# Will this change to a Trainium2 kernel pass its check?

The kernel runs 3 model parts in a row (w2v, aftf, olmo1) on the 8 cores of one Trainium2 chip. It is written with Tile and Bass and kept as a source tree under src/, which a build step joins into one file. The check builds it, runs it in the instruction-level simulator with the race detector on, and compares the outputs with a reference. The source before the change passes.

## The change

~~~diff
--- a/src/aftf/mix.py
+++ b/src/aftf/mix.py
@@ -10,13 +10,13 @@
     for k in range(8):
         step = nc.tensor.matmul(ps, lhsT=a[w][:, k, :], rhs=x[:, k], start=k == 0 and bias_row is None, stop=k == 7)
     return ps, s.pe.tick(step)
-def flip(K, s, bank, src, dst, ready):
-    nc, ps = K.nc, K.A.half(bank)
+def flip(K, s, ps, src, dst, ready):
+    nc = K.nc
     s.pe.wait(ready)
     for r in range(4):
         step = nc.tensor.transpose(ps[:, 128 * r : 128 * r + 128], src[:, 128 * r : 128 * r + 128], K.A["ident"][:, :])
     s.dve.wait(s.pe.tick(step))
-    return s.dve.tick(nc.vector.tensor_copy(dst[:, :, :], ps[:, 0:512].rearrange("p (r f) -> p r f", r=4)))
+    return s.dve.tick(nc.vector.tensor_copy(dst[:, :, :], ps.rearrange("p (r f) -> p r f", r=4)))
 def weigh(K, s, bank, src, ready):
     nc = K.nc
     s.pe.wait(ready)
@@ -37,15 +37,15 @@
         v, full = project(K, s, 1, "wv2")
         s.dve.wait(full, heavy)
         both = s.dve.tick(nc.vector.scalar_tensor_tensor(out=hvT[:, :], in0=v, scalar=vec[:, BV : BV + 1], in1=heT[:, :], op0=ALU.add, op1=ALU.mult))
-        he = flip(K, s, 4, heT, heN, heavy)
+        he = flip(K, s, a.half(3)[:, 0:512], heT, heN, heavy)
         q, full = project(K, s, 2, "wq2")
         s.act.wait(full)
         gate = s.act.tick(nc.scalar.activation(out=sig[:, :], in_=q, func=ACTF.Sigmoid, bias=vec[:, BQ : BQ + 1], scale=1.0))
-        hv = flip(K, s, 5, hvT, hvN, both)
-        s.dve.wait(weigh(K, s, 6, heN, he))
-        part = s.dve.tick(nc.vector.reciprocal(rden[:, :], a.bank(6)))
-        s.dve.wait(weigh(K, s, 7, hvN, hv), part)
-        part = s.dve.tick(nc.vector.tensor_tensor(out=rden[:, :], in0=rden[:, :], in1=a.bank(7), op=ALU.mult))
+        hv = flip(K, s, a.half(0)[:, 0:512], hvT, hvN, both)
+        s.dve.wait(weigh(K, s, 4, heN, he))
+        part = s.dve.tick(nc.vector.reciprocal(rden[:, :], a.bank(4)))
+        s.dve.wait(weigh(K, s, 5, hvN, hv), part)
+        part = s.dve.tick(nc.vector.tensor_tensor(out=rden[:, :], in0=rden[:, :], in1=a.bank(5), op=ALU.mult))
         s.dve.wait(part, gate)
         dst = a["mix2_s"][:, :, :].rearrange("p s (h i) -> p h s i", h=2)
         for h in range(2):
@@ -53,6 +53,6 @@
             step = nc.vector.tensor_tensor(out=dst[:, h], in0=two(rden), in1=two(sig), op=ALU.mult)
         s.dve.tick(step)
         s.last(s.pe, a["x1_d"], a["wk2"], a["wv2"], a["wq2"], a["bkrow"], a["ones"], a["ident"], a["nearT"])
-        s.last(s.dve, heT, hvT, sig, heN, hvN, rden, a["mix2_s"], vec, m, *a.pair)
+        s.last(s.dve, heT, hvT, sig, heN, hvN, rden, a["mix2_s"], vec, m, *a.pair[0:3])
         s.last(s.act, heT, sig, vec, m, a.pair[1])
 
--- a/src/aftf/near.py
+++ b/src/aftf/near.py
@@ -13,7 +13,7 @@
             s.pool.wait(ready)
             masked.append(s.pool.tick(nc.gpsimd.affine_select(out=diag, in_=diag, pattern=[[-1, 128]], compare_op=ALU.is_ge, fill=0.0, base=0, channel_multiplier=1)))
         for r in range(4):
-            ps = a.half(6 + r % 2)
+            ps = a.half(4 + r % 2)
             s.pe.wait(*masked, *emptied[r - 2 : r - 1])
             for t in range(r, 4):
                 step = nc.tensor.transpose(ps[:, 128 * t : 128 * t + 128], pos[:, t, 128 * r : 128 * r + 128], a["ident"][:, :])
@@ -21,5 +21,5 @@
             emptied.append(s.dve.tick(nc.vector.tensor_copy(nearT[:, r, 128 * r : 512], ps[:, 128 * r : 512])))
         s.last(s.pe, pos, a["ident"])
         s.last(s.act, m)
-        s.last(s.dve, nearT, a.pair[3])
+        s.last(s.dve, nearT, a.pair[2])
 
--- a/src/common/mlp.py
+++ b/src/common/mlp.py
@@ -3,41 +3,56 @@
 def chunks(T):
     n = 8 if 8 * T <= 512 else 4
     return [(r, n) for r in range(0, 8, n)]
-def up(K, p, tiles=range(4)):
-    nc, a = K.nc, K.A
-    h, w, hid, T = a[p.hd], a[p.wup], a[p.hid], p.T
-    steps = [(j, r0, nr) for j in tiles for r0, nr in chunks(T)]
-    used = a.pair[0 : (min(len(steps), 4) + 1) // 2]
-    with section(K, "up_" + p.hid) as s:
-        gelus = []
-        for i, (j, r0, nr) in enumerate(steps):
-            ps = a.bank(i % 4)[:, 0 : nr * T]
-            s.pe.wait(*gelus[i - 4 : i - 3])
+class Banks:
+    def __init__(self, K, s):
+        self.K, self.s, self.i, self.emptied = K, s, 0, []
+    def take(self, n):
+        self.s.pe.wait(*self.emptied[-2:-1] if self.i > 1 else ())
+        self.i += 1
+        return self.K.A.bank(6 + (self.i - 1) % 2)[:, 0:n]
+    def give(self, mark):
+        self.emptied.append(mark)
+        return mark
+def up(K, s, p, banks, tiles):
+    nc, a, T = K.nc, K.A, p.T
+    h, w, hid = a[p.hd], a[p.wup], a[p.hid]
+    for j in tiles:
+        for r0, nr in chunks(T):
+            ps = banks.take(nr * T)
             for k in range(8):
                 cols = h[:, r0 : r0 + nr, T * k : T * k + T]
                 mm = nc.tensor.matmul(ps, lhsT=w[:, k, 128 * j : 128 * j + 128], rhs=cols, start=k == 0, stop=k == 7)
             s.act.wait(s.pe.tick(mm))
-            b = a[p.vec][:, p.bup + j : p.bup + j + 1]
-            gelus.append(s.act.tick(nc.scalar.activation(out=hid[:, j, r0 * T : r0 * T + nr * T], in_=ps, func=ACTF.Gelu_apprx_tanh, bias=b)))
-        s.last(s.pe, h, w)
-        s.last(s.act, hid, a[p.vec], *used)
-def down(K, p, tiles=range(8)):
-    nc, a = K.nc, K.A
-    w, hid, out, T = a[p.wdn], a[p.hid], a[p.ps], p.T
-    steps = [(j, r0, nr) for j in tiles for r0, nr in chunks(T)]
-    used = a.pair[2 : 2 + (min(len(steps), 4) + 1) // 2]
-    with section(K, "down_" + p.hid) as s:
-        emptied = []
-        for i, (j, r0, nr) in enumerate(steps):
-            ps = a.bank(4 + i % 4)[:, 0 : nr * T]
-            s.pe.wait(*emptied[i - 4 : i - 3])
+            b, out = a[p.vec][:, p.bup + j : p.bup + j + 1], hid[:, j, r0 * T : r0 * T + nr * T]
+            banks.give(s.act.tick(nc.scalar.activation(out=out, in_=ps, func=ACTF.Gelu_apprx_tanh, bias=b)))
+            yield
+def down(K, s, p, banks, tiles):
+    nc, a, T = K.nc, K.A, p.T
+    w, hid, out = a[p.wdn], a[p.hid], a[p.ps]
+    s.pe.wait(*banks.emptied[-1:])
+    for j in tiles:
+        for r0, nr in chunks(T):
+            ps = banks.take(nr * T)
             for k in range(4):
                 mm = nc.tensor.matmul(ps, lhsT=w[:, k, 128 * j : 128 * j + 128], rhs=hid[:, k, r0 * T : r0 * T + nr * T], start=k == 0, stop=k == 3)
-            e, copy = ((s.dve, nc.vector.tensor_copy), (s.act, nc.scalar.copy))[i % 2]
+            e, copy = ((s.dve, nc.vector.tensor_copy), (s.act, nc.scalar.copy))[banks.i % 2]
             e.wait(s.pe.tick(mm))
-            dst, src = out[:, r0 : r0 + nr, T * j : T * j + T], ps.rearrange("p (s t) -> p s t", t=T)
-            emptied.append(e.tick(copy(dst, src)))
-        s.last(s.pe, w, hid)
-        for e in (s.dve, s.act):
-            s.last(e, out, *used)
+            banks.give(e.tick(copy(out[:, r0 : r0 + nr, T * j : T * j + T], ps.rearrange("p (s t) -> p s t", t=T))))
+            yield
+def run(K, p, ups=(), downs=(), beside=None, loads=()):
+    a = K.A
+    with section(K, f"mlp_{p.hid}_{len(ups)}{len(downs)}") as s:
+        banks, other = Banks(K, s), beside and beside(K, s)
+        for n, steps in ((2, up(K, s, p, banks, ups)), (1, down(K, s, p, banks, downs))):
+            for i, _ in enumerate(steps):
+                if banks.i == 1:
+                    K.stream.put(K, s, loads, (s.pe, 1))
+                for _ in range(n if other else 0):
+                    other.step()
+        if other:
+            other.close()
+        s.last(s.pe, *([a[p.hd], a[p.wup]] if ups else []), *([a[p.wdn]] if downs else []), a[p.hid])
+        s.last(s.act, a[p.hid], *([a[p.vec]] if ups else []), a.pair[3], *([a[p.ps]] if downs else []))
+        if downs:
+            s.last(s.dve, a[p.ps], a.pair[3])
 
--- a/src/common/section.py
+++ b/src/common/section.py
@@ -16,7 +16,8 @@
                 self.engine.wait_ge(clock.sem, n)
 class Section:
     def __init__(self, nc, sems, done):
-        self.done, self.at_end = done, []
+        self.done, self.at_end, self.loads = done, [], {}
+        self.sp = Clock(nc.sync, None)
         self.clocks = [Clock(getattr(nc, e), s) for e, s in zip(ENGINES, sems)]
         self.pe, self.act, self.dve, self.pool = self.clocks
     def free(self, mark, *tensors):
--- a/src/common/stream.py
+++ b/src/common/stream.py
@@ -1,20 +1,23 @@
-from src.common.section import whole
+from src.common.section import section, whole
 RING = 4
 class Stream:
     def __init__(self, tc):
         self.ring = [tc.alloc_semaphore(f"load{i}") for i in range(RING)]
         self.turn = 0
+    def put(self, K, s, loads, *marks):
+        s.sp.wait(*marks)
+        for tensor, dst, src in loads:
+            sem = self.ring[self.turn % RING]
+            n = s.loads.get(sem.num, 0)
+            if self.turn >= RING:
+                K.nc.sync.wait_ge(sem, n)
+            s.loads[sem.num] = n + 16
+            K.nc.sync.dma_start(out=dst, in_=src).then_inc(sem, 16)
+            s.done.setdefault((sem, n + 16), []).append(whole(tensor))
+            self.turn += 1
     def issue(self, K, name, loads):
-        done, count = {}, [0] * RING
-        with K.tc.tile_critical(name="load_" + name, done=done):
-            for tensor, dst, src in loads:
-                i = self.turn % RING
-                if self.turn >= RING:
-                    K.nc.sync.wait_ge(self.ring[i], count[i])
-                count[i] += 16
-                K.nc.sync.dma_start(out=dst, in_=src).then_inc(self.ring[i], 16)
-                done.setdefault((self.ring[i], count[i]), []).append(whole(tensor))
-                self.turn += 1
+        with section(K, "load_" + name) as s:
+            self.put(K, s, loads)
 def folded(K, name, src, k=8):
     t = K.A[name]
     return t, whole(t), K.ins[src][:, :].rearrange("(p k) n -> p k n", k=k)
--- a/src/olmo1/plan.py
+++ b/src/olmo1/plan.py
@@ -3,8 +3,8 @@
 GATE_AT = (0, 46, 86, 70)
 DOWN_AT = (26, 34, 181, 143)
 PLAN = {
-    **{f"gate{i}": (GATE_AT[i] * KB, (128, 2, 8, 256), BF16, (6, 6, 12, 13)[i], 16) for i in range(4)},
-    **{f"upw{i}": (GATE_AT[i] * KB + 8 * KB, (128, 2, 8, 256), BF16, (6, 6, 12, 13)[i], 16) for i in range(4)},
+    **{f"gate{i}": (GATE_AT[i] * KB, (128, 2, 8, 256), BF16, (8, 9, 12, 13)[i], 16) for i in range(4)},
+    **{f"upw{i}": (GATE_AT[i] * KB + 8 * KB, (128, 2, 8, 256), BF16, (8, 9, 12, 13)[i], 16) for i in range(4)},
     **{f"dn{i}": (DOWN_AT[i] * KB, (128, 8, 2, 256), BF16, (15, 15, 14, 14)[i], 17) for i in range(4)},
     "z3_s": (67 * KB, (128, 16, 32), BF16, 15, 16),
     "z3_d": (135 * KB, (128, 8, 512), BF16, 15, 16),
--- a/src/schedule.py
+++ b/src/schedule.py
@@ -26,58 +26,52 @@
     load_(K, "first", load.first(K))
     load.vectors(K)
     consts.make(K)
-    load_(K, "second", load.second(K) + aftf_load.early(K))
-    load.biases(K)
-    aftf_load.vectors(K)
-    olmo1_load.vectors(K)
     with exchange.round_of(K, 8, "h0_d0", "h0_d1", "mixA_d", "mixB_d", "hA_d", "hB_d", "pA_d", "x1_d"):
+        w2v_enter.run(K, 0)
+        load.cast(K)
         for b in range(2):
-            w2v_enter.run(K, b)
             project.columns(K, w2v_enter.COLUMNS[b])
-            exchange.gather(K, a[f"h0_d{b}"][:, :, :], a[f"h0_s{b}"][:, :, :].rearrange("p k t -> p (k t)"))
+            gather_rows(K, f"h0_d{b}", f"h0_s{b}")
+            if b == 0:
+                w2v_enter.run(K, 1)
+        qkv.run(K, 0)
+        qkv.run(K, 1, load.second(K) + aftf_load.early(K))
+        load.biases(K)
         load.residual(K)
-        qkv.run(K, 0)
-        qkv.run(K, 1)
         attend.run(K, w2v.A, (0, 1))
-        exchange.scatter(K, a["mixA_d"][:, :, :], a["mixA_s"][:, :, :])
-        attend.run(K, w2v.B, (0,))
+        scatter(K, "mixA_d", "mixA_s")
+        aftf_load.vectors(K)
+        olmo1_load.vectors(K)
         aftf_load.biases(K)
         project.run(K, A)
         project.columns(K, A)
-        exchange.gather(K, a["hA_d"][:, :, :], a["hA_s"][:, :, :].rearrange("p k t -> p (k t)"))
-        attend.run(K, w2v.B, (1,))
-        exchange.scatter(K, a["mixB_d"][:, :, :], a["mixB_s"][:, :, :])
-        mlp.up(K, A)
-        load_(K, "olmo1_0", olmo1_load.gate_up(K, 0) + olmo1_load.gate_up(K, 1))
-        mlp.down(K, A)
-        exchange.scatter(K, a["pA_d"][:, :, :], a["pA_s"][:, :, :])
+        gather_rows(K, "hA_d", "hA_s")
+        mlp.run(K, A, range(4), range(8), beside=lambda K, s: attend.Attend(K, s, w2v.B, (0, 1)))
+        scatter(K, "pA_d", "pA_s")
+        scatter(K, "mixB_d", "mixB_s")
+        near.run(K)
         project.run(K, B)
+        finish.run(K, A)
+        load_(K, "aftf_late", aftf_load.late(K) + olmo1_load.gate_up(K, 0))
+        enter.run(K, a["yA"])
         project.columns(K, B)
-        exchange.gather(K, a["hB_d"][:, :, :], a["hB_s"][:, :, :].rearrange("p k t -> p (k t)"))
-        near.run(K)
-        load_(K, "aftf_late", aftf_load.late(K))
-        finish.run(K, A)
-        enter.run(K, a["yA"])
-        mlp.up(K, B, (0, 1))
+        gather_rows(K, "hB_d", "hB_s")
         project.columns(K, aftf_groups.ENTER)
-        exchange.gather(K, a["x1_d"][:, :, :], a["x1_s"][:, :, :].rearrange("p k t -> p (k t)"))
-    mlp.up(K, B, (2, 3))
+        gather_rows(K, "x1_d", "x1_s")
+    mlp.run(K, B, range(4), loads=olmo1_load.gate_up(K, 1))
     with exchange.round_of(K, 5, "y0_root", "mix2_d", "h2_d", "p2_d", "pB_d"):
+        mix.run(K)
+        scatter(K, "mix2_d", "mix2_s")
         stores.send_stripes(K, a["y0_root"], w2v.A.stripes, a["yA"])
-        mlp.down(K, B, (0, 1))
-        mix.run(K)
-        exchange.scatter(K, a["mix2_d"][:, :, :], a["mix2_s"][:, :, :])
-        mlp.down(K, B, (2, 3, 4))
+        mlp.run(K, B, downs=(0, 1, 2, 3, 4))
         project.run(K, C)
-        mlp.down(K, B, (5, 6))
+        mlp.run(K, B, downs=(5, 6))
         project.columns(K, C)
-        exchange.gather(K, a["h2_d"][:, :, :], a["h2_s"][:, :, :].rearrange("p k t -> p (k t)"))
-        mlp.down(K, B, (7,))
-        exchange.scatter(K, a["pB_d"][:, :, :], a["pB_s"][:, :, :])
-        load_(K, "olmo1_2", olmo1_load.gate_up(K, 2) + olmo1_load.gate_up(K, 3))
-        mlp.up(K, C)
-        mlp.down(K, C)
-        exchange.scatter(K, a["p2_d"][:, :, :], a["p2_s"][:, :, :])
+        gather_rows(K, "h2_d", "h2_s")
+        mlp.run(K, B, downs=(7,))
+        scatter(K, "pB_d", "pB_s")
+        mlp.run(K, C, range(4), range(8), loads=olmo1_load.gate_up(K, 2) + olmo1_load.gate_up(K, 3))
+        scatter(K, "p2_d", "p2_s")
     with exchange.round_of(K, 3, "y0_root", "y1_root", "z3_d"):
         finish.run(K, B)
         load_(K, "olmo1_4", olmo1_load.down(K, 0) + olmo1_load.down(K, 1) + olmo1_load.down(K, 2) + olmo1_load.down(K, 3))
@@ -89,7 +83,7 @@
         stores.send_stripes(K, a["y1_root"], ((0, 1), (256, 1)), a["y2"])
     down.selector(K)
     with exchange.round_of(K, 6, "res3", "hid3_d0", "hid3_d1", "hid3_d2", "hid3_d3", "y2_root"):
-        exchange.scatter(K, a["res3"][:, :, :], a["y2c"][:, :, :])
+        scatter(K, "res3", "y2c")
         for q in range(4):
             gateup.quarter(K, q)
             exchange.gather(K, a[f"hid3_d{q}"][:, :, :], a[f"hid3_s{q}"][:, :, :].rearrange("p j t -> p (j t)"))
@@ -98,4 +92,8 @@
         down.run(K)
         stores.send_columns(K, a["y2_root"], a["y3"])
     stores.store(K, 2, a["y2_root"])
+def gather_rows(K, dst, src):
+    exchange.gather(K, K.A[dst][:, :, :], K.A[src][:, :, :].rearrange("p k t -> p (k t)"))
+def scatter(K, dst, src):
+    exchange.scatter(K, K.A[dst][:, :, :], K.A[src][:, :, :])
 
--- a/src/w2v/attend.py
+++ b/src/w2v/attend.py
@@ -10,25 +10,32 @@
         stop = min(end, (q // 256 + 1) * 256)
         yield q - g.spans[b][0], q // 256, q % 256 // 32, (stop - q) // 32
         q = stop
-def run(K, g, blocks):
-    a, todo = K.A, [u for b in blocks for u in units(g, b)]
-    n = len(todo)
-    ends = {sum(u[0] <= b for u in todo): b for b in blocks}
-    with section(K, f"attend{g.name}{blocks[0]}") as s:
-        exps, scaled, flipped, copied = [], [], [], []
-        for i in range(n + 5):
-            if i < n:
-                exps.append(weigh(K, s, g, todo[i], i, exps[i - 2 : i - 1], flipped[i - 4 : i - 3]))
-            if 0 <= i - 1 < n:
-                scaled.append(scale(K, s, i - 1, exps[i - 1]))
-            if 0 <= i - 3 < n:
-                flipped.append(flip(K, s, i - 3, scaled[i - 3], copied[i - 5 : i - 4]))
-            if 0 <= i - 4 < n:
-                copied.append(copy(K, s, todo[i - 4], i - 4, flipped[i - 4]))
-            if i - 4 in ends:
-                mix(K, s, g, ends[i - 4], copied[i - 6 : i - 4])
+class Attend:
+    def __init__(self, K, s, g, blocks):
+        self.K, self.s, self.g, self.blocks, self.i = K, s, g, blocks, 0
+        self.todo = [u for b in blocks for u in units(g, b)]
+        self.ends = {sum(u[0] <= b for u in self.todo): b for b in blocks}
+        self.exps, self.scaled, self.flipped, self.copied, self.mixed = [], [], [], [], []
+    def step(self):
+        K, s, g, i, n, copied = self.K, self.s, self.g, self.i, len(self.todo), self.copied
+        if i < n:
+            self.exps.append(weigh(K, s, g, self.todo[i], i, self.exps[i - 2 : i - 1], self.flipped[i - 4 : i - 3]))
+        if 0 <= i - 1 < n:
+            self.scaled.append(scale(K, s, i - 1, self.exps[i - 1]))
+        if 0 <= i - 4 < n:
+            copied.append(copy(K, s, self.todo[i - 4], i - 4, self.flipped[i - 4]))
+        if 0 <= i - 3 < n:
+            self.flipped.append(flip(K, s, i - 3, self.scaled[i - 3], copied[-1:]))
+        if i - 4 in self.ends:
+            self.mixed.append(mix(K, s, g, self.ends[i - 4], copied[i - 6 : i - 4], self.mixed[-1:]))
+        self.i += 1
+        return self.i < n + 5
+    def close(self):
+        while self.step():
+            pass
+        s, g, a, blocks = self.s, self.g, self.K.A, self.blocks
         s.last(s.pe, a["q" + g.name], a["kT"], a["v"], a["ident"], *(a[f"p{i}"] for i in range(4)), *(a[f"pT{2 * b + e}"] for b in blocks for e in range(2)))
-        s.last(s.dve, a[f"mix{g.name}_s"], a["att1"], a.pair[2], a.pair[3])
+        s.last(s.dve, a[f"mix{g.name}_s"], a["att1"], a.pair[2])
         s.last(s.act, a.pair[0], a.pair[1], a.pair[2])
 def weigh(K, s, g, unit, i, pair_free, p_free):
     nc, a = K.nc, K.A
@@ -52,7 +59,7 @@
     s.dve.wait(s.dve.tick(nc.vector.reciprocal(st[:, 2:3], st[:, 1:2])))
     return s.dve.tick(nc.vector.tensor_scalar(out=p[:, :], in0=p[:, :], scalar1=st[:, 2:3], scalar2=None, op0=ALU.mult))
 def flip(K, s, i, ready, bank_free):
-    nc, p, ps = K.nc, K.A[f"p{i % 4}"], K.A.half(4 + i % 2)
+    nc, p, ps = K.nc, K.A[f"p{i % 4}"], K.A.half(4)
     s.pe.wait(ready, *bank_free)
     for r in range(5):
         step = nc.tensor.transpose(ps[:, 128 * r : 128 * r + 128], p[:, 128 * r : 128 * r + 128], K.A["ident"][:, :])
@@ -60,17 +67,17 @@
 def copy(K, s, unit, i, ready):
     nc, a = K.nc, K.A
     b, e, _, c = unit
-    cols = a.half(4 + i % 2)[:, 0:640].rearrange("p (r t) -> p r t", r=5)
+    cols = a.half(4)[:, 0:640].rearrange("p (r t) -> p r t", r=5)
     clock, put = (s.dve, nc.vector.tensor_copy) if i % 4 == 3 else (s.act, nc.scalar.copy)
     clock.wait(ready)
     if e is None:
         put(a[f"pT{2 * b}"][:, :, c : c + 64], cols[:, :, 0:64])
         return clock.tick(put(a[f"pT{2 * b + 1}"][:, :, c : c + 64], cols[:, :, 64:128]))
     return clock.tick(put(a[f"pT{2 * b + e}"][:, :, c : c + 128], cols))
-def mix(K, s, g, b, ready):
+def mix(K, s, g, b, ready, bank_free):
     nc, a, n = K.nc, K.A, g.spans[b][1]
-    out = a.pair[3][:, b, 0:n]
-    s.pe.wait(*ready)
+    out = a.bank(5)[:, 0:n]
+    s.pe.wait(*ready, *bank_free)
     for r in range(5):
         for e in range(2):
             rows = slice(64 * e, 64 * e + 64)
@@ -80,5 +87,8 @@
         dst = a[f"mix{g.name}_s"][:, s0 : s0 + ns, 32 * h : 32 * h + 32]
         src = out[:, c : c + 32 * ns].rearrange("p (s i) -> p s i", i=32)
         step = nc.vector.tensor_copy(dst, src)
-    s.dve.tick(step)
+    return s.dve.tick(step)
+def run(K, g, blocks):
+    with section(K, f"attend{g.name}{blocks[0]}") as s:
+        Attend(K, s, g, blocks).close()
 
--- a/src/w2v/groups.py
+++ b/src/w2v/groups.py
@@ -7,5 +7,5 @@
         T=g.mine, mix=f"mix{n}_d", w="wo1", x="x" + n, z="zg", h=f"h{n}_s", scratch="stg1", row="AB".index(n), vec="vec1", gain=GM, bias=BM, eps=EPS,
         after="bd1", bank=bank, hd=f"h{n}_d", wup="wup1", hid="hid" + n, bup=BUP, wdn="wdn1", ps=f"p{n}_s", pd=f"p{n}_d", y="y" + n, all=f"y{n}_all",
     )
-GROUP = {"A": names(A, 0), "B": names(B, 4)}
+GROUP = {"A": names(A, 0), "B": names(B, 0)}
 
--- a/src/w2v/load.py
+++ b/src/w2v/load.py
@@ -22,7 +22,8 @@
     for name, c, n in (("g_a", GA, 8), ("b_a", BA, 8), ("b_q", BQ, 1), ("b_k", BK, 1), ("b_v", BV, 1), ("g_m", GM, 8), ("b_m", BM, 8)):
         nc.scalar.dma_start(out=s[:, c : c + n], in_=i["w2v_" + name][:].rearrange("(p k) -> p k", k=n))
     nc.scalar.dma_start(out=s[:, BUP : BUP + 4], in_=i["w2v_b_up"][:].rearrange("(j p) -> p j", p=128), allow_slow_non_contiguous=True)
-    nc.gpsimd.tensor_copy(K.A["vec1"][:, 0:39], s[:, 0:39])
+def cast(K):
+    K.nc.gpsimd.tensor_copy(K.A["vec1"][:, 0:39], K.A["vec1_b"][:, 0:39])
 def biases(K):
     nc, i, a = K.nc, K.ins, K.A
     nc.scalar.dma_start(out=a["bo1"][:, :], in_=i["w2v_b_o"][:].unsqueeze(0).broadcast_to([96, 1024]))
--- a/src/w2v/plan.py
+++ b/src/w2v/plan.py
@@ -8,15 +8,15 @@
     "wk1": (123 * KB, (128, 8, 128), BF16, 0, 1),
     "wv1": (125 * KB, (128, 8, 128), BF16, 0, 1),
     "vT": (190 * KB, (128, 640), BF16, 1, 1),
-    "qA": (46 * KB, (128, 512), BF16, 1, 5),
-    "qB": (47 * KB, (128, 768), BF16, 1, 5),
-    "kT": (48 * KB + 512, (128, 1280), BF16, 1, 5),
-    "v": (51 * KB, (128, 10, 128), BF16, 1, 5),
-    "p0": (54 * KB, (128, 640), BF16, 2, 5),
-    "p1": (54 * KB + 1280, (128, 640), BF16, 2, 5),
-    "p2": (54 * KB + 2560, (128, 640), BF16, 2, 5),
-    "p3": (54 * KB + 3840, (128, 640), BF16, 2, 5),
-    **{f"pT{i}": ((164, 181)[i // 2] * KB + 4480 * (i % 2), (128, 5, 448), BF16, 2, 5) for i in range(4)},
+    "qA": (46 * KB, (128, 512), BF16, 1, 6),
+    "qB": (47 * KB, (128, 768), BF16, 1, 6),
+    "kT": (48 * KB + 512, (128, 1280), BF16, 1, 6),
+    "v": (51 * KB, (128, 10, 128), BF16, 1, 6),
+    "p0": (54 * KB, (128, 640), BF16, 2, 6),
+    "p1": (54 * KB + 1280, (128, 640), BF16, 2, 6),
+    "p2": (54 * KB + 2560, (128, 640), BF16, 2, 6),
+    "p3": (54 * KB + 3840, (128, 640), BF16, 2, 6),
+    **{f"pT{i}": ((0, 181)[i // 2] * KB + 4480 * (i % 2), (128, 5, 448), BF16, 2, 6) for i in range(4)},
     "wo1": (70 * KB, (128, 8, 1024), BF16, 0, 7),
     "wup1": (86 * KB, (128, 8, 512), BF16, 0, 9),
     "wdn1": (94 * KB, (128, 4, 1024), BF16, 0, 11),
@@ -46,7 +46,7 @@
     "bd1": (68 * KB, (96, 1024), BF16, 0, 13),
     "st1": (62 * KB + 512, (128, 2, 16), F32, 0, 1),
     "stg1": (197 * KB + 768, (128, 2, 16), F32, 4, 13),
-    "att1": (63 * KB, (128, 20, 4), F32, 2, 5),
+    "att1": (63 * KB, (128, 20, 4), F32, 2, 6),
     "zg": (64 * KB, (96, 1024), BF16, 4, 7),
 }
 
--- a/src/w2v/qkv.py
+++ b/src/w2v/qkv.py
@@ -4,11 +4,12 @@
 from src.w2v.load import BK, BQ, BV
 def parts(h, k):
     return h[:, :, 80 * k : 80 * k + 64], h[:, :, 80 * k + 64 : 80 * k + 80]
-def run(K, b):
+def run(K, b, loads=()):
     nc, a = K.nc, K.A
     h, vec, kT, v = a[f"h0_d{b}"], a["vec1"], a["kT"], a["v"]
     with section(K, f"qkv{b}") as s:
         vT = biased(K, s, a["vT"], 0, a.pair[0], BV, s.pe.tick(columns(K, a.pair[0], "wv1", h)))
+        K.stream.put(K, s, loads, vT)
         biased(K, s, kT, BLOCK * b, a.pair[1], BK, s.pe.tick(columns(K, a.pair[1], "wk1", h)))
         queries(K, s, b, s.pe.tick(columns(K, a.pair[2], "wq1", h)))
         s.pe.wait(vT)
~~~

## Review

The diff moves several PSUM uses to other banks and changes sections, streams and lifetimes. This look starts from the names a.pair, a.half and a.bank in the diff. Where in src/ are the PSUM pairs defined, and which lines use each pair, half or bank?

~~~text
$ grep -rnE 'pair|half\(|bank\(|\.ps\b|bank=' src
src/olmo1/down.py:13:        out = [a.bank(4 + 2 * i)[:, 0:256] for i in range(2)]
src/olmo1/down.py:26:        s.last(s.dve, y, a.pair[2], a.pair[3])
src/olmo1/gateup.py:9:            ps, sg = a.pair[(2 * q + j) % 4], a[f"sg{j}"]
src/olmo1/gateup.py:20:            s.free(done, a.pair[(2 * q + j) % 4], sg)
src/olmo1/enter.py:16:    z, z3, vec, ps = a["zg2"], a["z3_s"], a["vec3"], a.half(2)
src/olmo1/enter.py:31:        s.free((s.dve, 1), z3, a.pair[1])
src/common/arena.py:22:        self.pair = [nc.alloc_psum_tensor(f"pair{i}", [128, 2, 512], F32) for i in range(PAIRS)]
src/common/arena.py:25:    def bank(self, i):
src/common/arena.py:26:        return self.pair[i // 2][:, i % 2, :]
src/common/arena.py:27:    def half(self, i):
src/common/arena.py:28:        return self.pair[i // 2][:, i % 2, :].bitcast(BF16)
src/common/mlp.py:10:    used = a.pair[0 : (min(len(steps), 4) + 1) // 2]
src/common/mlp.py:14:            ps = a.bank(i % 4)[:, 0 : nr * T]
src/common/mlp.py:26:    w, hid, out, T = a[p.wdn], a[p.hid], a[p.ps], p.T
src/common/mlp.py:28:    used = a.pair[2 : 2 + (min(len(steps), 4) + 1) // 2]
src/common/mlp.py:32:            ps = a.bank(4 + i % 4)[:, 0 : nr * T]
src/common/project.py:10:            ps, cols = a.bank(p.bank + half), slice(512 * half, 512 * half + 512)
src/common/project.py:22:        s.last(s.dve, z, a.pair[p.bank // 2])
src/common/project.py:26:    z, h, vec, ps = a[p.z], a[p.h], a[p.vec], a.half(p.bank + 2)
src/common/project.py:37:        s.last(s.dve, h, vec, a.pair[p.bank // 2 + 1])
src/common/finish.py:8:            ps, cols = a.bank(p.bank + half), slice(512 * half, 512 * half + 512)
src/common/finish.py:16:        s.last(s.dve, x, y, a.pair[p.bank // 2])
src/aftf/mix.py:7:    ps = a.bank(bank)
src/aftf/mix.py:14:    nc, ps = K.nc, K.A.half(bank)
src/aftf/mix.py:25:        step = nc.tensor.matmul(K.A.bank(bank)[:, cols], lhsT=src[:, r, :], rhs=K.A["nearT"][:, r, cols], start=r == 0, stop=r == 3, skip_group_check=True)
src/aftf/mix.py:46:        part = s.dve.tick(nc.vector.reciprocal(rden[:, :], a.bank(6)))
src/aftf/mix.py:48:        part = s.dve.tick(nc.vector.tensor_tensor(out=rden[:, :], in0=rden[:, :], in1=a.bank(7), op=ALU.mult))
src/aftf/mix.py:56:        s.last(s.dve, heT, hvT, sig, heN, hvN, rden, a["mix2_s"], vec, m, *a.pair)
src/aftf/mix.py:57:        s.last(s.act, heT, sig, vec, m, a.pair[1])
src/aftf/groups.py:3:ENTER = SimpleNamespace(T=MINE, z="zg2", h="x1_s", vec="vec2", gain=GA, bias=BA, bank=0)
src/aftf/groups.py:5:    T=MINE, mix="mix2_d", w="wo2", x="xC", z="zg2", h="h2_s", scratch="stg2", row=1, vec="vec2", gain=GM, bias=BM, eps=EPS, after="bd2", bank=0,
src/aftf/near.py:16:            ps = a.half(6 + r % 2)
src/aftf/near.py:24:        s.last(s.dve, nearT, a.pair[3])
src/w2v/groups.py:8:        after="bd1", bank=bank, hd=f"h{n}_d", wup="wup1", hid="hid" + n, bup=BUP, wdn="wdn1", ps=f"p{n}_s", pd=f"p{n}_d", y="y" + n, all=f"y{n}_all",
src/w2v/enter.py:6:COLUMNS = [SimpleNamespace(T=80, z=f"xe{b}", h=f"h0_s{b}", vec="vec1", gain=GA, bias=BA, bank=2 * b) for b in range(2)]
src/w2v/attend.py:31:        s.last(s.dve, a[f"mix{g.name}_s"], a["att1"], a.pair[2], a.pair[3])
src/w2v/attend.py:32:        s.last(s.act, a.pair[0], a.pair[1], a.pair[2])
src/w2v/attend.py:33:def weigh(K, s, g, unit, i, pair_free, p_free):
src/w2v/attend.py:36:    q, kT, ps, p, st = a["q" + g.name], a["kT"], a.pair[i % 2], a[f"p{i % 4}"], a["att1"][:, i, :]
src/w2v/attend.py:37:    s.pe.wait(*pair_free)
(50 lines in all)
~~~

The grep showed the pairs allocated at src/common/arena.py line 22 and half(i) and bank(i) as views of pair i // 2. Its list was cut at 40 of 50 lines. In that file, found through a.pair and a.half of the diff, how large is one bank, and how are SBUF tiles placed and their lifetimes enforced?

~~~text
$ cat -n src/common/arena.py | sed -n '1,70p'
1	from src.common.types import BF16, F32
2	SIZE = 205 * 1024
3	PAIRS = 4
4	def width(shape, dtype):
5	    n = 4 if dtype == F32 else 2
6	    for d in shape[1:]:
7	        n *= d
8	    return n
9	def check(plan):
10	    rows = [(o, o + width(s, t), a, b, n) for n, (o, s, t, a, b) in plan.items()]
11	    for i, (lo, hi, a, b, n) in enumerate(rows):
12	        assert hi <= SIZE and lo % 32 == 0, f"{n} ends at {hi}"
13	        for lo2, hi2, a2, b2, n2 in rows[:i]:
14	            assert hi <= lo2 or hi2 <= lo or b < a2 or b2 < a, f"{n} and {n2} share bytes in stages {max(a, a2)}..{min(b, b2)}"
15	class Arena:
16	    def __init__(self, nc, slab, plan):
17	        check(plan)
18	        base = nc.lookup_mloc(slab).addr
19	        self.t = {n: nc.alloc_sbuf_tensor_at(n, list(s), t, offset=base + o) for n, (o, s, t, _, _) in plan.items()}
20	        for name, shape in (("y0_root", [1280, 1024]), ("y1_root", [512, 1024]), ("y2_root", [256, 2048])):
21	            self.t[name] = nc.dram_tensor(name, shape, BF16)
22	        self.pair = [nc.alloc_psum_tensor(f"pair{i}", [128, 2, 512], F32) for i in range(PAIRS)]
23	    def __getitem__(self, name):
24	        return self.t[name]
25	    def bank(self, i):
26	        return self.pair[i // 2][:, i % 2, :]
27	    def half(self, i):
28	        return self.pair[i // 2][:, i % 2, :].bitcast(BF16)
~~~

This look starts from the diff hunk on src/common/section.py, which adds s.sp and s.loads. How do wait, tick, free and last work, and how many semaphores does a section take?

~~~text
$ cat -n src/common/section.py | sed -n '1,75p'
1	from contextlib import contextmanager
2	ENGINES = ("tensor", "scalar", "vector", "gpsimd")
3	def whole(t):
4	    return t[tuple(slice(None) for _ in t.shape)]
5	class Clock:
6	    def __init__(self, engine, sem):
7	        self.engine, self.sem, self.n, self.seen = engine, sem, 0, {}
8	    def tick(self, step):
9	        step.then_inc(self.sem, 1)
10	        self.n += 1
11	        return self, self.n
12	    def wait(self, *marks):
13	        for clock, n in marks:
14	            if self.seen.get(clock, 0) < n:
15	                self.seen[clock] = n
16	                self.engine.wait_ge(clock.sem, n)
17	class Section:
18	    def __init__(self, nc, sems, done):
19	        self.done, self.at_end = done, []
20	        self.clocks = [Clock(getattr(nc, e), s) for e, s in zip(ENGINES, sems)]
21	        self.pe, self.act, self.dve, self.pool = self.clocks
22	    def free(self, mark, *tensors):
23	        self.done.setdefault((mark[0].sem, mark[1]), []).extend(map(whole, tensors))
24	    def last(self, clock, *tensors):
25	        self.at_end.append((clock, tensors))
26	    def close(self):
27	        for clock, tensors in self.at_end:
28	            self.free((clock, clock.n), *tensors)
29	        for c in self.clocks:
30	            if c.n:
31	                self.done.setdefault((c.sem, c.n), [])
32	@contextmanager
33	def section(K, name):
34	    done = {}
35	    with K.nc.named_scope(name), K.tc.tile_critical(name=name, done=done):
36	        s = Section(K.nc, K.sems, done)
37	        yield s
38	        s.close()
~~~

section.py lines 6 to 38 showed that a section counts ticks from zero on K.sems and frees tensors through a done map; arena.py line 14 checks bytes by stage and line 22 makes eight banks of 512 F32. In the changed file src/w2v/attend.py, how many units has group B over blocks (0, 1), and which banks and tiles do the steps use?

~~~text
$ cat -n src/w2v/attend.py | sed -n '1,80p'
1	from src.common.section import section
2	from src.common.types import ACTF, ALU, AX
3	from src.w2v.config import BLOCK
4	def units(g, b):
5	    q0, n = g.spans[b]
6	    return [(b, e, q0 + 128 * i, 128 * i) for i in range(n // 128) for e in range(2)] + [(b, None, q0 + n - 64, n - 64)]
7	def pieces(g, b):
8	    q, end = g.spans[b][0], sum(g.spans[b])
9	    while q < end:
10	        stop = min(end, (q // 256 + 1) * 256)
11	        yield q - g.spans[b][0], q // 256, q % 256 // 32, (stop - q) // 32
12	        q = stop
13	def run(K, g, blocks):
14	    a, todo = K.A, [u for b in blocks for u in units(g, b)]
15	    n = len(todo)
16	    ends = {sum(u[0] <= b for u in todo): b for b in blocks}
17	    with section(K, f"attend{g.name}{blocks[0]}") as s:
18	        exps, scaled, flipped, copied = [], [], [], []
19	        for i in range(n + 5):
20	            if i < n:
21	                exps.append(weigh(K, s, g, todo[i], i, exps[i - 2 : i - 1], flipped[i - 4 : i - 3]))
22	            if 0 <= i - 1 < n:
23	                scaled.append(scale(K, s, i - 1, exps[i - 1]))
24	            if 0 <= i - 3 < n:
25	                flipped.append(flip(K, s, i - 3, scaled[i - 3], copied[i - 5 : i - 4]))
26	            if 0 <= i - 4 < n:
27	                copied.append(copy(K, s, todo[i - 4], i - 4, flipped[i - 4]))
28	            if i - 4 in ends:
29	                mix(K, s, g, ends[i - 4], copied[i - 6 : i - 4])
30	        s.last(s.pe, a["q" + g.name], a["kT"], a["v"], a["ident"], *(a[f"p{i}"] for i in range(4)), *(a[f"pT{2 * b + e}"] for b in blocks for e in range(2)))
31	        s.last(s.dve, a[f"mix{g.name}_s"], a["att1"], a.pair[2], a.pair[3])
32	        s.last(s.act, a.pair[0], a.pair[1], a.pair[2])
33	def weigh(K, s, g, unit, i, pair_free, p_free):
34	    nc, a = K.nc, K.A
35	    b, e, q0, _ = unit
36	    q, kT, ps, p, st = a["q" + g.name], a["kT"], a.pair[i % 2], a[f"p{i % 4}"], a["att1"][:, i, :]
37	    s.pe.wait(*pair_free)
38	    for half in range(2):
39	        c = BLOCK * b + 320 * half
40	        for e1 in (0, 1) if e is None else (e,):
41	            rows = slice(64 * e1, 64 * e1 + 64)
42	            out, cols = (ps[rows, half, 0:320], slice(q0, q0 + 64)) if e is None else (ps[:, half, 0:320], slice(q0, q0 + 128))
43	            step = nc.tensor.matmul(out, lhsT=q[rows, cols], rhs=kT[rows, c : c + 320], start=True, stop=True)
44	    s.dve.wait(s.pe.tick(step))
45	    top = s.dve.tick(nc.vector.tensor_reduce(out=st[:, 0:1], in_=ps[:, :, 0:320], axis=AX.XY, op=ALU.max, negate=True))
46	    s.act.wait(top, *p_free)
47	    out = p[:, :].rearrange("p (h c) -> p h c", h=2)
48	    return s.act.tick(nc.scalar.activation(out=out, in_=ps[:, :, 0:320], func=ACTF.Exp, bias=st[:, 0:1], scale=1.0, accum_out=st[:, 1:2]))
49	def scale(K, s, i, ready):
50	    nc, p, st = K.nc, K.A[f"p{i % 4}"], K.A["att1"][:, i, :]
51	    s.dve.wait(ready)
52	    s.dve.wait(s.dve.tick(nc.vector.reciprocal(st[:, 2:3], st[:, 1:2])))
53	    return s.dve.tick(nc.vector.tensor_scalar(out=p[:, :], in0=p[:, :], scalar1=st[:, 2:3], scalar2=None, op0=ALU.mult))
54	def flip(K, s, i, ready, bank_free):
55	    nc, p, ps = K.nc, K.A[f"p{i % 4}"], K.A.half(4 + i % 2)
56	    s.pe.wait(ready, *bank_free)
57	    for r in range(5):
58	        step = nc.tensor.transpose(ps[:, 128 * r : 128 * r + 128], p[:, 128 * r : 128 * r + 128], K.A["ident"][:, :])
59	    return s.pe.tick(step)
60	def copy(K, s, unit, i, ready):
61	    nc, a = K.nc, K.A
62	    b, e, _, c = unit
63	    cols = a.half(4 + i % 2)[:, 0:640].rearrange("p (r t) -> p r t", r=5)
64	    clock, put = (s.dve, nc.vector.tensor_copy) if i % 4 == 3 else (s.act, nc.scalar.copy)
65	    clock.wait(ready)
66	    if e is None:
67	        put(a[f"pT{2 * b}"][:, :, c : c + 64], cols[:, :, 0:64])
68	        return clock.tick(put(a[f"pT{2 * b + 1}"][:, :, c : c + 64], cols[:, :, 64:128]))
69	    return clock.tick(put(a[f"pT{2 * b + e}"][:, :, c : c + 128], cols))
70	def mix(K, s, g, b, ready):
71	    nc, a, n = K.nc, K.A, g.spans[b][1]
72	    out = a.pair[3][:, b, 0:n]
73	    s.pe.wait(*ready)
74	    for r in range(5):
75	        for e in range(2):
76	            rows = slice(64 * e, 64 * e + 64)
77	            step = nc.tensor.matmul(out[rows, :], lhsT=a["v"][:, 5 * b + r, rows], rhs=a[f"pT{2 * b + e}"][:, r, 0:n], start=r == 0, stop=r == 4)
78	    s.dve.wait(s.pe.tick(step))
79	    for c, h, s0, ns in pieces(g, b):
80	        dst = a[f"mix{g.name}_s"][:, s0 : s0 + ns, 32 * h : 32 * h + 32]
~~~

The arena lines showed that the plan check lets tiles share bytes if their stages do not meet. From the moved entries of src/w2v/plan.py, which tiles does that plan put at which bytes and stages, so that pT0 at 0 KB can be checked?

~~~text
$ grep -rnE 'KB.*(BF16|F32)|spans|stripes ?=|MINE ?=|mine=' src/w2v
src/w2v/config.py:10:    spans: tuple
src/w2v/plan.py:4:    **{f"xe{b}": ((155 + 2 * b) * KB, (80, 1024), BF16, 0, 0) for b in range(2)},
src/w2v/plan.py:5:    **{f"h0_s{b}": (159 * KB + 1280 * b, (128, 8, 80), BF16, 0, 1) for b in range(2)},
src/w2v/plan.py:6:    **{f"h0_d{b}": (10 * KB * b, (128, 8, 640), BF16, 0, 1) for b in range(2)},
src/w2v/plan.py:7:    "wq1": (121 * KB, (128, 8, 128), BF16, 0, 1),
src/w2v/plan.py:8:    "wk1": (123 * KB, (128, 8, 128), BF16, 0, 1),
src/w2v/plan.py:9:    "wv1": (125 * KB, (128, 8, 128), BF16, 0, 1),
src/w2v/plan.py:10:    "vT": (190 * KB, (128, 640), BF16, 1, 1),
src/w2v/plan.py:11:    "qA": (46 * KB, (128, 512), BF16, 1, 5),
src/w2v/plan.py:12:    "qB": (47 * KB, (128, 768), BF16, 1, 5),
src/w2v/plan.py:13:    "kT": (48 * KB + 512, (128, 1280), BF16, 1, 5),
src/w2v/plan.py:14:    "v": (51 * KB, (128, 10, 128), BF16, 1, 5),
src/w2v/plan.py:15:    "p0": (54 * KB, (128, 640), BF16, 2, 5),
src/w2v/plan.py:16:    "p1": (54 * KB + 1280, (128, 640), BF16, 2, 5),
src/w2v/plan.py:17:    "p2": (54 * KB + 2560, (128, 640), BF16, 2, 5),
src/w2v/plan.py:18:    "p3": (54 * KB + 3840, (128, 640), BF16, 2, 5),
src/w2v/plan.py:19:    **{f"pT{i}": ((164, 181)[i // 2] * KB + 4480 * (i % 2), (128, 5, 448), BF16, 2, 5) for i in range(4)},
src/w2v/plan.py:20:    "wo1": (70 * KB, (128, 8, 1024), BF16, 0, 7),
src/w2v/plan.py:21:    "wup1": (86 * KB, (128, 8, 512), BF16, 0, 9),
src/w2v/plan.py:22:    "wdn1": (94 * KB, (128, 4, 1024), BF16, 0, 11),
src/w2v/plan.py:23:    "xA": (102 * KB, (64, 1024), F32, 0, 8),
src/w2v/plan.py:24:    "xB": (106 * KB, (96, 1024), F32, 0, 13),
src/w2v/plan.py:25:    "xAb": (110 * KB, (64, 1024), BF16, 0, 1),
src/w2v/plan.py:26:    "xBb": (112 * KB, (96, 1024), BF16, 0, 1),
src/w2v/plan.py:27:    "mixA_s": (114 * KB, (128, 8, 64), BF16, 2, 4),
src/w2v/plan.py:28:    "mixA_d": (115 * KB, (128, 8, 64), BF16, 0, 4),
src/w2v/plan.py:29:    "mixB_s": (116 * KB, (128, 8, 96), BF16, 3, 7),
src/w2v/plan.py:30:    "mixB_d": (117 * KB + 512, (128, 8, 96), BF16, 0, 7),
src/w2v/plan.py:31:    "hA_s": (121 * KB, (128, 8, 64), BF16, 4, 6),
src/w2v/plan.py:32:    "hB_s": (122 * KB, (128, 8, 96), BF16, 7, 9),
src/w2v/plan.py:33:    "hA_d": (127 * KB, (128, 8, 512), BF16, 0, 6),
src/w2v/plan.py:34:    "hB_d": (143 * KB, (128, 8, 768), BF16, 0, 9),
src/w2v/plan.py:35:    "hidA": (155 * KB, (128, 4, 512), BF16, 6, 6),
src/w2v/plan.py:36:    "hidB": (159 * KB, (128, 4, 768), BF16, 9, 11),
src/w2v/plan.py:37:    "pA_s": (165 * KB, (128, 8, 512), BF16, 6, 8),
src/w2v/plan.py:38:    "pA_d": (173 * KB, (128, 8, 512), BF16, 0, 8),
src/w2v/plan.py:39:    "pB_s": (181 * KB, (128, 8, 768), BF16, 11, 13),
src/w2v/plan.py:40:    "pB_d": (143 * KB, (128, 8, 768), BF16, 11, 13),
src/w2v/plan.py:41:    "yA": (193 * KB, (64, 1024), BF16, 8, 10),
src/w2v/plan.py:42:    "yB": (195 * KB, (96, 1024), BF16, 13, 14),
(52 lines in all)
~~~

The attend lines give B, if its spans are 448 and 320 wide, likely 7 + 5 units; p and PSUM slices use i - 4 and i - 2. The moved pT0 and pT1 span 0 to 8960, over h0_d0 (stage 0 to 1). Hazards: bytes against the aftf plan; destination tiles of a round; loads on the sync queue; bank 4 with one buffer; reordered schedule. Which other tiles lie at 0 and 46 KB in src/aftf/plan.py?

~~~text
$ grep -rnE 'KB.*(BF16|F32)' src/aftf/plan.py
4:    "pos": (42 * KB, (128, 4, 512), BF16, 0, 9),
5:    "nearT": (16 * KB, (128, 4, 512), BF16, 6, 10),
6:    "wq2": (22 * KB, (128, 8, 128), BF16, 0, 10),
7:    "wk2": (24 * KB, (128, 8, 128), BF16, 0, 10),
8:    "wv2": (20 * KB, (128, 8, 128), BF16, 0, 10),
9:    "wup2": (26 * KB, (128, 8, 512), BF16, 0, 14),
10:    "wdn2": (34 * KB, (128, 4, 1024), BF16, 0, 14),
11:    "wo2": (70 * KB, (128, 8, 1024), BF16, 8, 12),
12:    "x1_s": (123 * KB + 512, (128, 8, 64), BF16, 8, 10),
13:    "x1_d": (135 * KB, (128, 8, 512), BF16, 0, 10),
14:    "heT": (62 * KB, (128, 512), BF16, 10, 10),
15:    "hvT": (63 * KB, (128, 512), BF16, 10, 10),
16:    "sig": (64 * KB, (128, 512), BF16, 10, 10),
17:    "heN": (65 * KB, (128, 4, 128), BF16, 10, 10),
18:    "hvN": (66 * KB, (128, 4, 128), BF16, 10, 10),
19:    "rden": (114 * KB, (128, 512), F32, 10, 10),
20:    "mix2_s": (119 * KB, (128, 8, 64), BF16, 10, 12),
21:    "mix2_d": (120 * KB, (128, 8, 64), BF16, 10, 12),
22:    "xC": (110 * KB, (64, 1024), F32, 8, 15),
23:    "zg2": (116 * KB, (64, 1024), BF16, 8, 15),
24:    "h2_s": (124 * KB + 512, (128, 8, 64), BF16, 12, 14),
25:    "h2_d": (127 * KB, (128, 8, 512), BF16, 12, 14),
26:    "hid2": (155 * KB, (128, 4, 512), BF16, 14, 14),
27:    "p2_s": (165 * KB, (128, 8, 512), BF16, 14, 15),
28:    "p2_d": (173 * KB, (128, 8, 512), BF16, 14, 15),
29:    "y2": (193 * KB, (64, 1024), BF16, 15, 17),
30:    "bo2": (199 * KB, (64, 1024), BF16, 5, 8),
31:    "bd2": (201 * KB, (64, 1024), BF16, 5, 15),
32:    "vec2": (197 * KB + 160, (128, 40), F32, 0, 15),
33:    "vec2_b": (198 * KB, (128, 40), BF16, 0, 5),
34:    "stg2": (197 * KB + 512, (128, 3, 16), F32, 4, 15),
35:    "negmax": (198 * KB + 512, (128, 8), F32, 5, 10),
36:    "bkrow": (198 * KB + 128, (1, 128), BF16, 0, 10),
~~~

This look follows the schedule hunk, which reorders scatter and gather in rounds. How does src/common/exchange.py open a round, guard its destination tiles, place its sends on queues and count arrivals?

~~~text
$ grep -rnE '^.*[^ ].*$' src/common/exchange.py
1:from contextlib import contextmanager
2:from concourse import mybir
3:from concourse.replica_groups import get_cc_xor_peer_info
4:from src.common.section import whole
5:from src.common.types import CORES, GROUPS
6:@contextmanager
7:def round_of(K, transfers, *filled):
8:    outs = [whole(K.A[n]) for n in filled]
9:    with K.tc.collective(replica_groups=GROUPS, shared_outs=outs, sems=transfers) as cc:
10:        K.round = (cc, iter(cc.sems))
11:        yield
12:        assert next(K.round[1], None) is None, "the round has transfers left"
13:def send(K, dst, src, **how):
14:    cc, sems = K.round
15:    arrived = next(sems)
16:    with K.nc.named_scope("send_" + src.tensor.name):
17:        inc = cc.remote_dma_broadcast_einops(dst, src, remote_sem=arrived, **how)
18:        cc.wait_inc(arrived, inc, acquire=[dst])
19:def gather(K, dst, src):
20:    send(K, dst, src, repeat="R p c -> S p R c")
21:def scatter(K, dst, src):
22:    send(K, dst, src, rearrange="R p S c -> S p R c")
23:def to_root(K, dst, parts):
24:    cc, sems = K.round
25:    arrived = next(sems)
26:    for place, src in parts(0):
27:        K.nc.gpsimd.dma_start(out=place, in_=src)
28:    for arm in K.tc.SwitchCoreId([mybir.EngineType.Pool], n=128):
29:        rank = arm.logical % CORES
30:        if rank:
31:            peer = get_cc_xor_peer_info(arm.logical, rank)
32:            for place, src in parts(rank):
33:                cc.remote_dma(place, src, remote_sem=arrived, pid=peer.peer_pid, routing_id=peer.peer_routing_id, dma_engine_mask=peer.peer_dma_mask)
34:        else:
35:            masks = [get_cc_xor_peer_info(arm.logical + r, r).peer_dma_mask for r in range(1, CORES)]
36:            cc.wait_entry_barrier(synchronizes=[whole(dst)])
37:            cc.wait_inc(arrived, len(parts(0)) * sum(m.bit_count() for m in masks), acquire=[whole(dst)])
~~~

The plans showed disjoint bytes per stage at the moved tiles; exchange.py lines 14 to 18 take the semaphores in call order, and the diff has eight and five sends. A new hazard: put waits on the sync queue even with loads=(), leaving a wait with no DMA behind it in qkv0. How does tile_critical order engines?

~~~text
$ grep -rnE 'tile_critical|critical_(exit|end|done)|done: |_critical' docs
(library or docs, not printed)
~~~

The grep in docs pointed to trainium-docs/programming-models/02-tile.md, lines 118 to 155, for sections with done and their entry and exit. Does a done map order a wait on the sync queue that no later counted instruction follows?

~~~text
$ cat -n docs/trainium-docs/programming-models/02-tile.md | sed -n '114,162p'
(library or docs, not printed)
~~~

The document says that values in a section with done= are relative to its entry: Tile keeps the count of a listed semaphore up to the close of the context and adds what it was at entry to the wait_ge of the body. So the bare wait of put fits the accounting. The instructions of one body are for the kernel to order against each other. In the changed src/aftf/mix.py, does anything order the flips into banks 3 and 0 after the last reader of bank 0?

~~~text
$ cat -n src/aftf/mix.py | sed -n '1,58p'
1	from src.aftf.config import BQ, BV
2	from src.common.section import section
3	from src.common.types import ACTF, ALU, AX
4	def project(K, s, bank, w, bias_row=None):
5	    nc, a = K.nc, K.A
6	    x = a["x1_d"][:, :, :].rearrange("p r (k h i) -> p k h r i", k=8, h=2)
7	    ps = a.bank(bank)
8	    if bias_row is not None:
9	        nc.tensor.matmul(ps, lhsT=bias_row, rhs=a["ones"][:, :], start=True, stop=False)
10	    for k in range(8):
11	        step = nc.tensor.matmul(ps, lhsT=a[w][:, k, :], rhs=x[:, k], start=k == 0 and bias_row is None, stop=k == 7)
12	    return ps, s.pe.tick(step)
13	def flip(K, s, bank, src, dst, ready):
14	    nc, ps = K.nc, K.A.half(bank)
15	    s.pe.wait(ready)
16	    for r in range(4):
17	        step = nc.tensor.transpose(ps[:, 128 * r : 128 * r + 128], src[:, 128 * r : 128 * r + 128], K.A["ident"][:, :])
18	    s.dve.wait(s.pe.tick(step))
19	    return s.dve.tick(nc.vector.tensor_copy(dst[:, :, :], ps[:, 0:512].rearrange("p (r f) -> p r f", r=4)))
20	def weigh(K, s, bank, src, ready):
21	    nc = K.nc
22	    s.pe.wait(ready)
23	    for r in range(4):
24	        cols = slice(128 * r, 512)
25	        step = nc.tensor.matmul(K.A.bank(bank)[:, cols], lhsT=src[:, r, :], rhs=K.A["nearT"][:, r, cols], start=r == 0, stop=r == 3, skip_group_check=True)
26	    return s.pe.tick(step)
27	def run(K):
28	    nc, a = K.nc, K.A
29	    vec, m = a["vec2"], a["negmax"]
30	    heT, hvT, sig, heN, hvN, rden = (a[n] for n in ("heT", "hvT", "sig", "heN", "hvN", "rden"))
31	    with section(K, "mix") as s:
32	        k, full = project(K, s, 0, "wk2", a["bkrow"][:, :])
33	        s.dve.wait(full)
34	        top = s.dve.tick(nc.vector.tensor_reduce(out=m[:, 4:5], in_=k, axis=AX.X, op=ALU.max, negate=True))
35	        s.act.wait(top)
36	        heavy = s.act.tick(nc.scalar.activation(out=heT[:, :], in_=k, func=ACTF.Exp, bias=m[:, 4:5], scale=1.0))
37	        v, full = project(K, s, 1, "wv2")
38	        s.dve.wait(full, heavy)
39	        both = s.dve.tick(nc.vector.scalar_tensor_tensor(out=hvT[:, :], in0=v, scalar=vec[:, BV : BV + 1], in1=heT[:, :], op0=ALU.add, op1=ALU.mult))
40	        he = flip(K, s, 4, heT, heN, heavy)
41	        q, full = project(K, s, 2, "wq2")
42	        s.act.wait(full)
43	        gate = s.act.tick(nc.scalar.activation(out=sig[:, :], in_=q, func=ACTF.Sigmoid, bias=vec[:, BQ : BQ + 1], scale=1.0))
44	        hv = flip(K, s, 5, hvT, hvN, both)
45	        s.dve.wait(weigh(K, s, 6, heN, he))
46	        part = s.dve.tick(nc.vector.reciprocal(rden[:, :], a.bank(6)))
47	        s.dve.wait(weigh(K, s, 7, hvN, hv), part)
48	        part = s.dve.tick(nc.vector.tensor_tensor(out=rden[:, :], in0=rden[:, :], in1=a.bank(7), op=ALU.mult))
49	        s.dve.wait(part, gate)
50	        dst = a["mix2_s"][:, :, :].rearrange("p s (h i) -> p h s i", h=2)
51	        for h in range(2):
52	            two = lambda t: t[:, 256 * h : 256 * h + 256].rearrange("p (s i) -> p s i", i=32)
53	            step = nc.vector.tensor_tensor(out=dst[:, h], in0=two(rden), in1=two(sig), op=ALU.mult)
54	        s.dve.tick(step)
55	        s.last(s.pe, a["x1_d"], a["wk2"], a["wv2"], a["wq2"], a["bkrow"], a["ones"], a["ident"], a["nearT"])
56	        s.last(s.dve, heT, hvT, sig, heN, hvN, rden, a["mix2_s"], vec, m, *a.pair)
57	        s.last(s.act, heT, sig, vec, m, a.pair[1])
~~~

This look follows the hunk on src/w2v/load.py, which splits the cast from the vectors, and the schedule hunk, which moves load.second into qkv1. Which tiles do first, second, vectors, residual and biases fill, and does any step now placed before them read these tiles?

~~~text
$ cat -n src/w2v/load.py | sed -n '1,45p'
1	from concourse import bass
2	from src.common.stream import blocked, folded
3	from src.common.types import ALU
4	from src.w2v.config import A, B, rows
5	GA, BA, BQ, BK, BV, GM, BM, BUP = 0, 8, 16, 17, 18, 19, 27, 35
6	def first(K):
7	    x, out = K.ins["w2v_x"], []
8	    for b in range(2):
9	        t = K.A[f"xe{b}"]
10	        out.append((t, t[0:64, :], x[bass.ds(K.rank * 64 + 640 * b, 64), :]))
11	        out.append((t, t[64:80, :], x[bass.ds(K.rank * 16 + 640 * b + 512, 16), :]))
12	    return out + [folded(K, f"w{n}1", "w2v_w_" + n) for n in "kqv"]
13	def second(K):
14	    rest = []
15	    for g in (A, B):
16	        t = K.A[f"x{g.name}b"]
17	        for h, (start, step) in enumerate(g.stripes):
18	            rest.append((t, t[32 * h : 32 * h + 32, :], rows(K.ins["w2v_x"], start, step, K.rank * 32, 32)))
19	    return rest + [blocked(K, "wo1", "w2v_w_o"), folded(K, "wup1", "w2v_w_up"), blocked(K, "wdn1", "w2v_w_down")]
20	def vectors(K):
21	    nc, i, s = K.nc, K.ins, K.A["vec1_b"]
22	    for name, c, n in (("g_a", GA, 8), ("b_a", BA, 8), ("b_q", BQ, 1), ("b_k", BK, 1), ("b_v", BV, 1), ("g_m", GM, 8), ("b_m", BM, 8)):
23	        nc.scalar.dma_start(out=s[:, c : c + n], in_=i["w2v_" + name][:].rearrange("(p k) -> p k", k=n))
24	    nc.scalar.dma_start(out=s[:, BUP : BUP + 4], in_=i["w2v_b_up"][:].rearrange("(j p) -> p j", p=128), allow_slow_non_contiguous=True)
25	    nc.gpsimd.tensor_copy(K.A["vec1"][:, 0:39], s[:, 0:39])
26	def biases(K):
27	    nc, i, a = K.nc, K.ins, K.A
28	    nc.scalar.dma_start(out=a["bo1"][:, :], in_=i["w2v_b_o"][:].unsqueeze(0).broadcast_to([96, 1024]))
29	    nc.scalar.dma_start(out=a["bd1"][:, :], in_=i["w2v_b_down"][:].unsqueeze(0).broadcast_to([96, 1024]))
30	def residual(K):
31	    for g in (A, B):
32	        x = K.A["x" + g.name]
33	        K.nc.gpsimd.tensor_tensor(out=x[:, :], in0=K.A[f"x{g.name}b"][:, :], in1=K.A["bo1"][0 : g.mine, :], op=ALU.add)
~~~

This look follows the diff hunk that puts w2v_enter.run(K, 0) ahead of load.cast(K). Does src/w2v/enter.py read vec1, bo1 or another late tile in that first step?

~~~text
$ grep -rnE 'vec|a\[|spans|K\.A|Group\(|BLOCK =|MINE|wait\(|tick\(' src/w2v/enter.py
6:COLUMNS = [SimpleNamespace(T=80, z=f"xe{b}", h=f"h0_s{b}", vec="vec1", gain=GA, bias=BA, bank=2 * b) for b in range(2)]
8:    nc, a = K.nc, K.A
9:    x, sc = a[f"xe{b}"], a["st1"][0:80, b, :]
12:        s.dve.wait(norms.rstd(s, nc, sc, EPS, a["power"][0:80, 0:1], ready))
13:        s.dve.tick(norms.normalize(nc, x[:, :], x[:, :], sc))
14:        s.last(s.dve, x, a["st1"])
15:        s.last(s.pool, a["power"])
~~~

The last grep showed that w2v/enter.py lines 8 to 15 use xe, st1 and power, not vec1; it did not show the spans. In mix.py PE waits heavy at the first flip and both at the second, so bank 0 is read out before reuse. Spans, early and late loads, and project.py stay unread. Does the check pass with those points open?

## Verdict

1. The change runs attend B beside mlp A, cuts mlp to banks 6 and 7, reorders the sends within rounds and moves loads into sections.
2. Banks: attend now flips into bank 4 only. In the new step copy i-4 precedes flip i-3, and flip waits copied[-1:]. mix uses bank 5 and waits mixed[-1:]. Banks.take waits emptied[-2:-1], the previous reader of its bank.
3. mix.py: the flip into bank 0 waits both, which waits heavy, the exp reading bank 0. The section uses banks 0 to 5, matching pair[0:3].
4. Bytes: pT0 and pT1 span 0 to 8960 until stage 6. h0_d0 ends at stage 1, gate0 begins at 8, and nearT starts at 16 KB. pA_s at 165 KB is clear of pT0. gate1 at 46 KB starts at stage 9, after qA, qB, kT and v. By the document, tensors that alloc_sbuf_tensor_at placed on shared bytes under different names count as aliases, and Tile orders accesses to them except among the instructions of one body.
5. Semaphores: the values of a body are relative to its entry, so the bare sync wait of put with no loads looks harmless. In mlp PE tick 1 precedes the put, so no cycle shows.
6. Rounds: eight and five sends match the declared counts.
7. Schedule: enter reads no vec1 on the lines found; load.second precedes load.residual, which reads xAb, xBb and bo1.
8. Open: group spans against 20 att1 slots (likely 12 units), aftf loads and project.py were not read; these weigh little. The main risk, the single bank 4, comes out ordered, so a pass is likely.

Forecast: passes.

## The check

~~~text
tile_stack_w2v_aftf_olmo1.py: 35 modules, 1009 lines
Relative error of output 0 in the simulator: 3.563e-03
Relative error of output 1 in the simulator: 4.766e-03
Relative error of output 2 in the simulator: 5.773e-03
1 passed
~~~

## What the pass rests on

The check passed, which left the reason open. The changed attend.py puts each flip into bank 4, where two banks alternated before, and the diff shows copied[-1:] as the guard. Does the run fail, and with which accesses, once flip waits just for the scaled tile and not for the previous copy?

In src/w2v/attend.py flip transposes each unit into half(4), and PE waits copied[-1:] so that the copy of the previous unit has read the bank. Without this wait flip waits only for scaled[i - 3], a DVE tick two steps earlier, which says nothing of copy i - 4. Three copies in four run on ACT; there, while i < n, the copy stands behind exp(i), and exp(i) itself waits for the DVE reduction. Thus PE should overwrite bank 4 while ACT still has to read, or is reading, the previous unit, with no semaphore between them.

~~~diff
--- a/src/w2v/attend.py
+++ b/src/w2v/attend.py
@@ -60,7 +60,7 @@
     return s.dve.tick(nc.vector.tensor_scalar(out=p[:, :], in0=p[:, :], scalar1=st[:, 2:3], scalar2=None, op0=ALU.mult))
 def flip(K, s, i, ready, bank_free):
     nc, p, ps = K.nc, K.A[f"p{i % 4}"], K.A.half(4)
-    s.pe.wait(ready, *bank_free)
+    s.pe.wait(ready)
     for r in range(5):
         step = nc.tensor.transpose(ps[:, 128 * r : 128 * r + 128], p[:, 128 * r : 128 * r + 128], K.A["ident"][:, :])
     return s.pe.tick(step)
~~~

Data race: the race detector should raise RaceCondition in the first attend section, attendA0, between a PE transpose writing bank 4 of pair2 and the ACT copy reading it.

~~~text
tile_stack_w2v_aftf_olmo1.py: 35 modules, 1009 lines
E   concourse.bass_interp.WorkerRaceCondition: Worker process crashed during simulation: 1 (exit code 1), 2 (exit code 1), 3 (exit code 1), 4 (exit code 1), 5 (exit code 1), 6 (exit code 1), 7 (exit code 1), 8 (exit code 1)
E   Worker 1 raised bass_rust.PsumBankConflict: PSUM bank conflict (core 0): Activation READ(pair2) and the earlier PE WRITE(pair2) both use PSUM bank 4, partitions 0-31, and nothing orders them: the earlier instruction is PE instruction #155 and engine Activation is only synchronized with PE instructions through #139. Two engines may not access one 2048-byte PSUM bank within the same 32-partition quadrant at the same time, reads included and whether or not their bytes overlap (here partitions 0-127 on PE and 0-127 on Activation): the bank is one single-ported RAM per partition and the hardware does not arbitrate. On trn2 the NEFF runs to completion and NRT reports TRAINIUM_NC_ERROR_TYPE_PSUM_COLLISION (NRT_EXEC_COMPLETED_WITH_ERR, code 1004), a colliding read can return corrupted data and a colliding Activation or DVE write is mostly dropped; measured for every pairing of a PE write, an Activation read or write and a DVE read or write in one block, clean across quadrants and across banks. Order the two with a semaphore wait, or put them on different banks. (neuron-cc's scheduler fen
E   Prior Instruction I-634 :  PE Matmult out=[dt.bfloat16@pair2_set+128:[[2048, 128], [1, 128]]] in=[dt.bfloat16@timed_kernel/ident_94_set:[[128, 128], [1, 128]], dt.bfloat16@timed_kernel/p3_115_set+128:[[640, 128], [1, 128]]] start_tensor_calc=True stop_tensor_calc=True is_transpose=True tile_size=(128, 128) tile_position=(0, 0)  layer=timed_kernel/attendA0
E   Current Instruction I-593 : ACT TensorCopy wait:S[DMAHOSTGEN0_88]>=16 out=[dt.bfloat16@timed_kernel/pT0_116_set:[[2240, 128], [448, 5], [1, 128]]] in=[dt.bfloat16@pair2_set:[[2048, 128], [1, 640]]]  update:S[steps_scalar]++1 layer=timed_kernel/attendA0
E   Prior WRITE AP: PhysicalAccessPattern(ap=[[2048, 128], [1, 128]], offset=128, dtype=dt.bfloat16, dynamic_ap_info=None, memref='pair2', memsetref='pair2_set', shape_register=None, bass_ap=None)
E   Current READ AP: PhysicalAccessPattern(ap=[[2048, 128], [1, 640]], offset=0, dtype=dt.bfloat16, dynamic_ap_info=None, memref='pair2', memsetref='pair2_set', shape_register=None, bass_ap=None)
E   Prior Instruction Traceback:
E     File "test_sim_stack_w2v_aftf_olmo1.py", line 1161, in test_tile_stack_w2v_aftf_olmo1
E       _rtest()
E     File "test_sim_stack_w2v_aftf_olmo1.py", line 867, in test_tile_stack_w2v_aftf_olmo1
E       _ret = tile_stack_w2v_aftf_olmo1_kernel(tc, ins, outs)
E     File "src/main.py:6, in tile_stack_w2v_aftf_olmo1_kernel
E       schedule__run(tc, ins, outs)
E     File "src/schedule.py:22, in schedule__run
E       schedule__stages(K)
E     File "src/schedule.py:41, in schedule__stages
E       w2v_attend__run(K, w2v_config__A, (0, 1))
E     File "src/w2v/attend.py:93, in w2v_attend__run
E       w2v_attend__Attend(K, s, g, blocks).close()
E     File "src/w2v/attend.py:34, in close
E       while self.step():
E     File "src/w2v/attend.py:28, in step
E       self.flipped.append(w2v_attend__flip(K, s, i - 3, self.scaled[i - 3], copied[-1:]))
E     File "src/w2v/attend.py:65, in w2v_attend__flip
E       step = nc.tensor.transpose(ps[:, 128 * r : 128 * r + 128], p[:, 128 * r : 128 * r + 128], K.A["ident"][:, :])
E   Current Instruction Traceback:
E     File "test_sim_stack_w2v_aftf_olmo1.py", line 1161, in test_tile_stack_w2v_aftf_olmo1
E       _rtest()
E     File "test_sim_stack_w2v_aftf_olmo1.py", line 867, in test_tile_stack_w2v_aftf_olmo1
E       _ret = tile_stack_w2v_aftf_olmo1_kernel(tc, ins, outs)
E     File "src/main.py:6, in tile_stack_w2v_aftf_olmo1_kernel
E       schedule__run(tc, ins, outs)
E     File "src/schedule.py:22, in schedule__run
E       schedule__stages(K)
E     File "src/schedule.py:41, in schedule__stages
E       w2v_attend__run(K, w2v_config__A, (0, 1))
E     File "src/w2v/attend.py:93, in w2v_attend__run
E       w2v_attend__Attend(K, s, g, blocks).close()
E     File "src/w2v/attend.py:34, in close
E       while self.step():
...
E       copied.append(w2v_attend__copy(K, s, self.todo[i - 4], i - 4, self.flipped[i - 4]))
E     File "src/w2v/attend.py:76, in w2v_attend__copy
E       return clock.tick(put(a[f"pT{2 * b + e}"][:, :, c : c + 128], cols))
E   (The other workers' errors are in this exception's `raised`, and on stderr.)
1 failed
~~~

## Why

In src/w2v/attend.py the changed flip puts each unit into half(4), bank 4 of pair2, and from the second unit on PE waits copied[-1:], the copy of the unit before. Removing that wait alone made the run fail in attendA0: worker 1 raised PsumBankConflict, since the ACT copy into pT0 read bank 4 after a PE transpose of p3 had written it, with nothing ordering the two. The runs do not isolate the Banks waits, the waits in mix.py, the moved tiles or the reordered sends.

Both before the change and in the version that passed, each flip of attend.py that reused a bank within its section waited for the copy that had read the bank's previous unit; with that wait taken out, the changed kernel failed.

Read before the verdict: src/common/arena.py:1-70, src/common/section.py:1-75, src/w2v/attend.py:1-80, docs/trainium-docs/programming-models/02-tile.md:114-162, src/aftf/mix.py:1-58, src/w2v/load.py:1-45.
